# Will this change to a Trainium2 kernel pass its check?

The kernel runs 3 model parts in a row (whispd, granmoe, helium) on the 8 cores of one Trainium2 chip. It is written with Tile and Bass and kept as a source tree under src/, which a build step joins into one file. The check builds it, runs it in the instruction-level simulator with the race detector on, and compares the outputs with a reference. The source before the change passes.

## The change

~~~diff
--- a/src/schedule.py
+++ b/src/schedule.py
@@ -39,63 +39,67 @@
 def self_attention(k, index):
     t = k.t
     wait(k, k.pe, ("consts.pool", 1), ("consts.dve", 2))
+    warm.spin(k, 30, bank=3)
     norms.statistics(k, index)
     norms.normalize(k)
+    cross_kv.turned(k, 0, index)
+    cross_kv.lifted(k, 0)
     norms.first_gains(k)
     qkv.seed(k)
     biases.keys(k)
     norms.turn_in(k)
+    cross_kv.product_keys(k, 0, index)
+    cross_kv.keys_copied(k, 0)
+    cross_kv.product_values(k, 0, index)
+    cross_kv.values_copied(k, 0)
     qkv.queries(k, index)
     qkv.keys(k, index)
-    cross_kv.turned(k, 0, index)
-    cross_kv.lifted(k, 0)
+    qkv.values(k, index)
     self_attn.scores(k)
     self_attn.maxima(k)
     consts.below_keys(k, 0, 3)
-    qkv.values(k, index)
     self_attn.rows(k)
     biases.values(k)
     self_attn.shift(k)
-    cross_kv.product_keys(k, 0, index)
-    self_attn.mix(k)
-    cross_kv.keys_copied(k, 0)
     cross_kv.turned(k, 1, index)
     cross_kv.lifted(k, 1)
-    cross_kv.product_values(k, 0, index)
-    cross_kv.values_copied(k, 0)
+    self_attn.mix(k)
+    warm.spin(k, 8, bank=2)
     self_attn.turned(k)
     out_proj.gather(k, "heads", t.mix_t, t.mix_all, ("self.dve", 7))
     source_tiles(k, index)
     out_proj.project(k, "heads", index, "wo", 2, t.mix_all)
 def source_tiles(k, index):
-    for i in range(1, 5):
+    for i in range(1, 4):
         cross_kv.turned(k, i + 1, index)
         cross_kv.lifted(k, i + 1)
         cross_kv.product_keys(k, i, index)
         cross_kv.keys_copied(k, i)
         cross_kv.product_values(k, i, index)
         cross_kv.values_copied(k, i)
+        if i == 1:
+            consts.below_keys(k, 3, 7)
         if i == 2:
-            consts.below_keys(k, 3, 7)
             out_proj.seed_x(k, index)
-        if i == 3:
-            cross_kv.piece(k, 0)
-            consts.below_keys(k, 7, 12)
+    cross_kv.turned(k, 5, index)
+    cross_kv.lifted(k, 5)
+    cross_kv.piece(k, 0)
+    consts.below_keys(k, 7, 12)
     norms.other_gains(k)
 def cross_attention(k, index):
     t = k.t
+    cross_kv.product_keys(k, 4, index)
+    cross_kv.product_values(k, 4, index)
+    cross_q.seed(k)
+    norms.before_cross(k)
+    cross_kv.keys_copied(k, 4)
+    cross_kv.values_copied(k, 4)
     cross_kv.product_keys(k, 5, index)
+    cross_q.emit(k, index)
     cross_kv.product_values(k, 5, index)
-    cross_q.seed(k)
-    wait(k, k.pe, ("kv.vals", 5))
-    warm.spin(k, 6, bank=3)
-    norms.before_cross(k)
     cross_kv.keys_copied(k, 5)
     cross_kv.values_copied(k, 5)
     cross_kv.piece(k, 1)
-    cross_q.emit(k, index)
-    wait(k, k.pe, ("kv.keys", 10))
-    warm.spin(k, 8, bank=6)
     cross_attn.emit(k, lambda: out_proj.seed_bias(k))
     cross_attn.finish(k)
     out_proj.gather(k, "heads2", t.mix_t2, t.mix_all2, ("cross.mix_t", 1))
--- a/src/whispd/cross_kv.py
+++ b/src/whispd/cross_kv.py
@@ -9,7 +9,7 @@
 OWN = 6
 PIECES = ((0, 4), (4, 6))
 KEYS = (6, 5)
-VALUES = (3, 2, 3, 2, 3, 7)
+VALUES = (3, 2, 3, 2, 7, 7)
 def values(t, i):
     return t.values_c[:, i, 0 : HEADS * WIDE].rearrange("p (h e) -> p h e", h=HEADS)
 def turned(k, i, index):
@@ -34,7 +34,7 @@
     t, mem_t = k.t, k.t.mem_t[:, i % 2]
     if i == 0:
         need(k, k.pe, index, "wcv.0")
-    wait(k, k.pe, ("kv.vals", max(i - 1, 0)))
+    wait(k, k.pe, ("kv.vals", 5 if i == 5 else max(i - 1, 0)), ("kv.mem_t", 6 if i == 4 else i + 1))
     chain(k.pe, k.ps[VALUES[i]][:, 0:192], [(mem_t[:, c, :], t.wcv[:, c, :]) for c in range(6)], opens=True).then_inc(k.sem("kv.pv"), 1)
 def keys_copied(k, i):
     wait(k, k.dve, ("kv.pk", i + 1), ("bias.dve", 2))
--- a/src/whispd/loads.py
+++ b/src/whispd/loads.py
@@ -27,12 +27,12 @@
     mem = [Load(f"mem.{a}", k.t.mem[:, a:b, :], mem[:, a:b, :]) for a, b in ((0, 1), (1, 3), (3, 6))]
     return [
         Load("x", k.t.x[:], k.ins["whispd_x"].rearrange("(p r) d -> r p d", p=2)),
+        mem[0],
+        *_rows(k, "wck", "w_ck"),
+        *_rows(k, "wcv", "w_cv"),
         *_rows(k, "wq", "w_q"),
         *_rows(k, "wk", "w_k"),
         *_rows(k, "wv", "w_v"),
-        mem[0],
-        *_rows(k, "wck", "w_ck"),
-        *_rows(k, "wcv", "w_cv"),
         *mem[1:],
         *_rows(k, "wo", "w_o", 2),
         *_rows(k, "wcq", "w_cq"),
--- a/src/whispd/norms.py
+++ b/src/whispd/norms.py
@@ -28,6 +28,7 @@
     k.dve.wait_ge(k.sem("gains.dve"), 2)
     k.act.wait_ge(k.sem("gains.dve"), 2)
 def before_cross(k):
+    wait(k, k.pe, ("kv.vals", 4))
     prenorm.residual(k, "ln_c", residual(k, "heads"), _of(k, c.GAIN_C), _of(k, c.BIAS_C), 2, k.t.h_t[:, :, 0:96])
 def before_mlp(k):
     prenorm.residual(k, "ln_m", residual(k, "heads2"), _of(k, c.GAIN_M), _of(k, c.BIAS_M), 2, k.t.h_t[:, :, 0:96])
--- a/src/whispd/qkv.py
+++ b/src/whispd/qkv.py
@@ -35,6 +35,7 @@
 def values(k, index):
     t, pe, bank = k.t, k.pe, k.ps[3]
     need(k, pe, index, "wv.0")
+    wait(k, pe, ("kv.vals", 1))
     for j in range(2):
         last = chain(pe, bank[0:ROWS, j * 192 : j * 192 + 192], [(t.h_t[:, c, j * 96 : j * 96 + 96], t.wv[:, c, :]) for c in range(6)], opens=j == 0)
     last.then_inc(k.sem("qkv.pe"), 1)
~~~

## Review

Nothing has been printed yet except the change, which moves source-tile work of cross_kv, reorders loads and changes PSUM bank choices. This call asks which files src/ holds, so that the definitions behind the moved calls can be opened.

~~~text
$ wc -l src/*
    1 src/NAME
  206 src/build.py
   35 src/common/arena.py
   33 src/common/consts.py
   22 src/common/context.py
   49 src/common/exchange.py
   15 src/common/kinds.py
    9 src/common/matmul.py
    3 src/common/order.py
   14 src/common/plan.py
   58 src/common/prenorm.py
   14 src/common/routes.py
   15 src/common/softmax.py
   20 src/common/stream.py
    6 src/common/tables.py
    6 src/common/transpose.py
    7 src/common/vectors.py
    3 src/common/warm.py
   40 src/granmoe/combine.py
    9 src/granmoe/config.py
   65 src/granmoe/experts.py
   18 src/granmoe/fold.py
   26 src/granmoe/loads.py
   35 src/granmoe/plan.py
   48 src/granmoe/tokens.py
   53 src/helium/attend.py
   34 src/helium/cache.py
   11 src/helium/config.py
   25 src/helium/loads.py
   28 src/helium/output.py
   48 src/helium/plan.py
   44 src/helium/qkv.py
   28 src/helium/tokens.py
   24 src/main.py
  158 src/schedule.py
   29 src/whispd/biases.py
   13 src/whispd/config.py
   90 src/whispd/cross_attn.py
   53 src/whispd/cross_kv.py
   22 src/whispd/cross_q.py
   34 src/whispd/handover.py
   42 src/whispd/loads.py
   47 src/whispd/mlp.py
   33 src/whispd/norms.py
   31 src/whispd/out_proj.py
   62 src/whispd/plan.py
   42 src/whispd/qkv.py
   66 src/whispd/self_attn.py
 1774 total
~~~

Nothing about cross_kv beyond the hunks of the change is printed yet. This call asks how each function of src/whispd/cross_kv.py waits, which banks it uses and which semaphores it increments.

~~~text
$ cat -n src/whispd/cross_kv.py | sed -n '1,80p'
1	from src.common import exchange
2	from src.common.matmul import chain
3	from src.common.order import wait
4	from src.common.stream import need
5	from src.common.transpose import turn
6	from src.whispd import biases
7	from src.whispd.config import E, HEADS, WIDE
8	from src.whispd.qkv import pair_and_third
9	OWN = 6
10	PIECES = ((0, 4), (4, 6))
11	KEYS = (6, 5)
12	VALUES = (3, 2, 3, 2, 3, 7)
13	def values(t, i):
14	    return t.values_c[:, i, 0 : HEADS * WIDE].rearrange("p (h e) -> p h e", h=HEADS)
15	def turned(k, i, index):
16	    t = k.t
17	    need(k, k.pe, index, f"mem.{(0, 1, 1, 3, 3, 3)[i]}")
18	    wait(k, k.pe, ("kv.mem_t", i))
19	    turn(k.pe, [(k.pb[7][:, c * 128 : c * 128 + 128], t.mem[:, i, c:768:6]) for c in range(6)], t.ident).then_inc(k.sem("kv.turned"), 1)
20	def lifted(k, i):
21	    t = k.t
22	    wait(k, k.act, ("kv.turned", i + 1), ("kv.pv", max(i - 1, 0)))
23	    k.act.copy(out=t.mem_t[:, i % 2], in_=k.pb[7][:, 0:768].rearrange("p (c r) -> p c r", c=6)).then_inc(k.sem("kv.mem_t"), 1)
24	def product_keys(k, i, index):
25	    t, ps, mem_t = k.t, k.ps[KEYS[i % 2]], k.t.mem_t[:, i % 2]
26	    if i == 0:
27	        need(k, k.pe, index, "wck.0")
28	        wait(k, k.pe, ("bias.dve", 2))
29	    wait(k, k.pe, ("kv.keys", max(2 * i - 2, 0)), ("kv.mem_t", i + 1))
30	    for n, (out, cols) in enumerate(pair_and_third(ps, 128)):
31	        last = chain(k.pe, out, [(t.wck[:, c, cols], mem_t[:, c, :]) for c in range(6)], opens=n == 0)
32	    last.then_inc(k.sem("kv.pk"), 1)
33	def product_values(k, i, index):
34	    t, mem_t = k.t, k.t.mem_t[:, i % 2]
35	    if i == 0:
36	        need(k, k.pe, index, "wcv.0")
37	    wait(k, k.pe, ("kv.vals", max(i - 1, 0)))
38	    chain(k.pe, k.ps[VALUES[i]][:, 0:192], [(mem_t[:, c, :], t.wcv[:, c, :]) for c in range(6)], opens=True).then_inc(k.sem("kv.pv"), 1)
39	def keys_copied(k, i):
40	    wait(k, k.dve, ("kv.pk", i + 1), ("bias.dve", 2))
41	    biases.keys_out(k, k.t.keys_c[0:E, i], k.ps[KEYS[i % 2]], 0, 128, k.sem("kv.keys"))
42	def values_copied(k, i):
43	    wait(k, k.act, ("kv.pv", i + 1))
44	    by_head = k.ps[VALUES[i]][:, 0:192].rearrange("r (h e) -> r h e", h=HEADS)
45	    k.act.copy(out=values(k.t, i)[:, :, 0:E], in_=by_head).then_inc(k.sem("kv.vals"), 1)
46	def piece(k, n):
47	    t, (lo, hi) = k.t, PIECES[n]
48	    wait(k, k.pool, ("kv.keys", 2 * hi), ("kv.vals", hi))
49	    flat = lambda ap: ap.rearrange("p i h e -> p (i h e)")
50	    exchange.across_halves(k, f"kv.in{n}", [
51	        (flat(t.keys_c[0:E, OWN + lo : OWN + hi]), flat(t.keys_c[0:E, lo:hi])),
52	        tuple(t.values_c[:, a + lo : a + hi].rearrange("p i w -> p (i w)") for a in (OWN, 0)),
53	    ])
~~~

The lines showed 53 lines of src/whispd/cross_kv.py: banks 6 and 5 for keys, bank 7 for turning, VALUES for values, and mem_t alternates by i modulo 2. Hazards to check: bank 3 shared between kv values and qkv; bank 7 after VALUES[4]. Which banks does src/whispd/qkv.py write for queries, keys and values, and behind which waits?

~~~text
$ cat -n src/whispd/qkv.py | sed -n '1,42p'
1	from src.common.kinds import ds
2	from src.common.matmul import chain, row
3	from src.common.order import wait
4	from src.common.prenorm import ORDER, ready
5	from src.common.stream import need
6	from src.whispd import biases
7	from src.whispd.config import B_Q, E, ROWS
8	def pair_and_third(bank, n):
9	    return ((bank[:, 0:n], slice(0, 2 * E)), (bank[0:E, n : 2 * n], slice(2 * E, 3 * E)))
10	def seed(k):
11	    wait(k, k.pe, ("vec.keys", 48))
12	    for i, (out, cols) in enumerate(pair_and_third(k.ps[4], ROWS)):
13	        row(k.pe, out, k.t.rows[0:1, B_Q + cols.start : B_Q + cols.stop], k.t.ones[0:1, 0:ROWS], opens=i == 0)
14	def queries(k, index):
15	    t, act, bank = k.t, k.sem("qkv.act"), k.ps[4]
16	    need(k, k.pe, index, "wq.0")
17	    mine = ds(k.at.pe_rows, ROWS)
18	    for out, cols in pair_and_third(bank, ROWS):
19	        for c in ORDER:
20	            if cols.start == 0:
21	                ready(k, k.pe, "ln_a", c)
22	            last = chain(k.pe, out, [(t.wq[:, c, cols], t.h_t[:, c, mine])])
23	    last.then_inc(k.sem("qkv.pe"), 1)
24	    k.act.wait_ge(k.sem("qkv.pe"), 1)
25	    k.act.copy(out=t.queries[0:E, 0:3:2, :], in_=bank[0:E, 0 : 2 * ROWS].rearrange("e (h q) -> e h q", h=2)).then_inc(act, 1)
26	    k.act.copy(out=t.queries[0:E, 1, :], in_=bank[E : 2 * E, 0:ROWS]).then_inc(act, 1)
27	def keys(k, index):
28	    t, pe = k.t, k.pe
29	    need(k, pe, index, "wk.0")
30	    for i, (out, cols) in enumerate(pair_and_third(k.ps[2], 2 * ROWS)):
31	        last = chain(pe, out, [(t.wk[:, c, cols], t.h_t[:, c, :]) for c in range(6)], opens=i == 0)
32	    last.then_inc(k.sem("qkv.pe"), 1)
33	    wait(k, k.dve, ("qkv.pe", 2), ("bias.dve", 2))
34	    biases.keys_out(k, t.keys[0:E], k.ps[2], 1, 2 * ROWS, k.sem("qkv.dve"))
35	def values(k, index):
36	    t, pe, bank = k.t, k.pe, k.ps[3]
37	    need(k, pe, index, "wv.0")
38	    for j in range(2):
39	        last = chain(pe, bank[0:ROWS, j * 192 : j * 192 + 192], [(t.h_t[:, c, j * 96 : j * 96 + 96], t.wv[:, c, :]) for c in range(6)], opens=j == 0)
40	    last.then_inc(k.sem("qkv.pe"), 1)
41	    k.act.wait_ge(k.sem("qkv.pe"), 3)
42	    k.act.copy(out=t.values[:, :, :, 0:E], in_=bank[0:ROWS, 0:384].rearrange("r (j h e) -> r j h e", j=2, h=3)).then_inc(k.sem("qkv.act"), 1)
~~~

keys_copied calls biases.keys_out, whose body was not shown. Which engine and semaphores do the functions of src/whispd/biases.py use?

~~~text
$ cat -n src/whispd/biases.py | sed -n '1,29p'
1	from src.common.kinds import ADD
2	from src.common.matmul import row
3	from src.common.order import wait
4	from src.whispd.config import B_CK, B_CV, B_K, B_V, E
5	def keys(k):
6	    t, dve, bank = k.t, k.dve, k.ps[6]
7	    for n, first in enumerate((B_CK, B_K)):
8	        for h in range(3):
9	            at, column = E if h == 1 else 0, 3 * n + h
10	            last = row(k.pe, bank[at : at + E, column : column + 1], t.rows[0:1, first + h * E : first + h * E + E], t.ones[0:1, 0:1], opens=column < 2)
11	    last.then_inc(k.sem("bias.pe"), 1)
12	    wait(k, dve, ("bias.pe", 1))
13	    by_head = bank[:, 0:6].rearrange("e (n h) -> e n h", n=2)
14	    for some, heads in ((slice(0, E), slice(0, 3, 2)), (slice(E, 2 * E), slice(1, 2))):
15	        dve.tensor_copy(out=t.k_bias[some, :, heads], in_=by_head[some, :, heads]).then_inc(k.sem("bias.dve"), 1)
16	def values(k):
17	    t, bank = k.t, k.ps[1]
18	    wait(k, k.pe, ("vec.values", 48))
19	    for n, first in enumerate((B_CV, B_V)):
20	        last = row(k.pe, bank[:, 192 * n : 192 * n + 192], t.ones[0:1, 0:128], t.rows[0:1, first : first + 192], opens=n == 0)
21	    last.then_inc(k.sem("bias.pe"), 1)
22	    wait(k, k.dve, ("bias.pe", 2))
23	    k.dve.tensor_copy(out=t.v_bias[:].rearrange("p n v -> p (n v)"), in_=bank[:, 0:384]).then_inc(k.sem("bias.dve"), 1)
24	def keys_out(k, out, bank, n, width, sem):
25	    t, dve = k.t, k.dve
26	    both = bank[0:E, 0 : 2 * width].rearrange("e (h r) -> e h r", h=2)
27	    wide = t.k_bias[0:E, n, 0:3:2].rearrange("e (h o) -> e h o", o=1).broadcast_to([E, 2, width])
28	    dve.tensor_tensor(out=out[:, 0:3:2, :], in0=both, in1=wide, op=ADD).then_inc(sem, 1)
29	    dve.tensor_scalar(out=out[:, 1, :], in0=bank[E : 2 * E, 0:width], scalar1=t.k_bias[E : 2 * E, n, 1:2], scalar2=None, op0=ADD).then_inc(sem, 1)
~~~

The schedule calls norms before and between the moved tiles, and its body was not shown. Which banks, engines and counts does src/whispd/norms.py use?

~~~text
$ cat -n src/whispd/norms.py | sed -n '1,33p'
1	from src.common import prenorm
2	from src.common.order import wait
3	from src.common.stream import need
4	from src.whispd import config as c
5	from src.whispd.out_proj import residual
6	def _of(k, first):
7	    return k.t.gains[:, first : first + 6]
8	def _tiles(k):
9	    return [[(k.t.x[:, i, lo : lo + 384], lo, []) for lo in (0, 384)] for i in range(2)]
10	def statistics(k, index):
11	    need(k, k.dve, index, "x")
12	    prenorm.statistics(k, "ln_a", _tiles(k))
13	def normalize(k):
14	    prenorm.normalize(k, "ln_a", _tiles(k))
15	def first_gains(k):
16	    t = k.t
17	    k.dve.wait_ge(k.sem("vec.gain"), 32)
18	    k.dve.tensor_copy(out=t.gains[:, 0:12], in_=t.gains_in[:, 0:12]).then_inc(k.sem("gains.dve"), 1)
19	def turn_in(k):
20	    t = k.t
21	    k.dve.wait_ge(k.sem("gains.dve"), 1)
22	    k.act.wait_ge(k.sem("gains.dve"), 1)
23	    ready = [[("ln_a.dve", 8 + 2 * i), ("consts.pool", 1)] for i in range(2)]
24	    prenorm.transposed(k, "ln_a", 2, _of(k, c.GAIN_A), _of(k, c.BIAS_A), 2, t.h_t, ready)
25	def other_gains(k):
26	    wait(k, k.dve, ("vec.cross", 48), ("vec.mlp", 80))
27	    k.dve.tensor_copy(out=k.t.gains[:, 12:36], in_=k.t.gains_in[:, 12:36]).then_inc(k.sem("gains.dve"), 1)
28	    k.dve.wait_ge(k.sem("gains.dve"), 2)
29	    k.act.wait_ge(k.sem("gains.dve"), 2)
30	def before_cross(k):
31	    prenorm.residual(k, "ln_c", residual(k, "heads"), _of(k, c.GAIN_C), _of(k, c.BIAS_C), 2, k.t.h_t[:, :, 0:96])
32	def before_mlp(k):
33	    prenorm.residual(k, "ln_m", residual(k, "heads2"), _of(k, c.GAIN_M), _of(k, c.BIAS_M), 2, k.t.h_t[:, :, 0:96])
~~~

norms.before_cross passes into prenorm.residual, seen in the change. Which PSUM banks and waits does src/common/prenorm.py have?

~~~text
$ cat -n src/common/prenorm.py | sed -n '1,58p'
1	from src.common.kinds import ADD, FN, MUL, SUB
2	from src.common.order import wait
3	from src.common.transpose import turn
4	EPS = 1e-5
5	def statistics(k, name, tiles):
6	    t, d = k.t, k.sem(name + ".dve")
7	    for i, tile in enumerate(tiles):
8	        for j, (src, _, waits) in enumerate(tile):
9	            wait(k, k.dve, *waits)
10	            k.dve.bn_stats(out=t.ln_stats[:, i, j, :], in_=src).then_inc(d, 1)
11	        k.dve.wait_ge(d, 3 * i + 2)
12	        k.dve.bn_aggr(out=t.ln_mean[:, i, :], in_=t.ln_stats[:, i].rearrange("p a b -> p (a b)")).then_inc(d, 1)
13	        rstd(k, name, i)
14	def rstd(k, name, i):
15	    t, a = k.t, k.sem(name + ".act")
16	    wait(k, k.act, (name + ".dve", 3 * i + 3))
17	    k.act.activation(out=t.ln_rstd[:, i : i + 1], in_=t.ln_mean[:, i, 1:2], func=FN.Ln, bias=EPS).then_inc(a, 1)
18	    k.act.wait_ge(a, 2 * i + 1)
19	    k.act.activation(out=t.ln_rstd[:, i : i + 1], in_=t.ln_rstd[:, i : i + 1], func=FN.Exp, scale=-0.5).then_inc(a, 1)
20	def normalize(k, name, tiles):
21	    t, d = k.t, k.sem(name + ".dve")
22	    for i, tile in enumerate(tiles):
23	        k.dve.wait_ge(k.sem(name + ".act"), 2 * i + 2)
24	        for src, first, _ in tile:
25	            xn = t.xn[:, i, first : first + src.shape[-1]]
26	            k.dve.tensor_scalar(out=xn, in0=src, scalar1=t.ln_mean[:, i, 0:1], scalar2=t.ln_rstd[:, i : i + 1], op0=SUB, op1=MUL).then_inc(d, 1)
27	def normalize_banks(k, name, tile):
28	    t, d = k.t, k.sem(name + ".dve")
29	    (one, _, _), (two, first, _) = tile
30	    k.dve.wait_ge(k.sem(name + ".act"), 2)
31	    k.dve.scalar_tensor_tensor(out=t.ln_shift[:], in0=t.ln_mean[:, 0, 0:1], scalar=-1.0, in1=t.ln_rstd[:, 0:1], op0=MUL, op1=MUL).then_inc(d, 1)
32	    k.dve.tensor_scalar(out=t.xn[:, 0, 0:first], in0=one, scalar1=t.ln_mean[:, 0, 0:1], scalar2=t.ln_rstd[:, 0:1], op0=SUB, op1=MUL).then_inc(d, 1)
33	    wait(k, k.act, (name + ".dve", 4))
34	    k.act.activation(out=t.xn[:, 0, first:768], in_=two, func=FN.Identity, scale=t.ln_rstd[:, 0:1], bias=t.ln_shift[:, 0:1]).then_inc(k.sem(name + ".act"), 1)
35	def transposed(k, name, m, gain, bias, bank, out, ready_at):
36	    t, rows = k.t, 96 * m
37	    for i in range(m):
38	        wait(k, k.pe, *ready_at[i])
39	        for part in (0, 1):
40	            dst = k.pb[bank + part]
41	            last = turn(k.pe, [(dst[:, c * rows + i * 96 : c * rows + i * 96 + 96], t.xn[:, i, 3 * part + c : 768 : 6]) for c in range(3)], t.ident)
42	            if i == m - 1:
43	                last.then_inc(k.sem(name + ".pe"), 1)
44	    k.dve.wait_ge(k.sem(name + ".pe"), 1)
45	    for c in range(3):
46	        src = k.pb[bank][:, c * rows : (c + 1) * rows]
47	        k.dve.tensor_scalar(out=out[:, c, :], in0=src, scalar1=gain[:, c : c + 1], scalar2=bias[:, c : c + 1], op0=MUL, op1=ADD).then_inc(k.sem(name + ".lo"), 1)
48	    k.act.wait_ge(k.sem(name + ".pe"), 2)
49	    for c in range(3, 6):
50	        src = k.pb[bank + 1][:, (c - 3) * rows : (c - 2) * rows]
51	        k.act.activation(out=out[:, c, :], in_=src, func=FN.Identity, scale=gain[:, c : c + 1], bias=bias[:, c : c + 1]).then_inc(k.sem(name + ".hi"), 1)
52	def residual(k, name, tile, gain, bias, bank, out):
53	    statistics(k, name, [tile])
54	    normalize_banks(k, name, tile)
55	    transposed(k, name, 1, gain, bias, bank, out, [[(name + ".dve", 5), (name + ".act", 3)]])
56	ORDER = (0, 3, 1, 4, 2, 5)
57	def ready(k, engine, name, c):
58	    engine.wait_ge(k.sem(name + (".lo" if c < 3 else ".hi")), c % 3 + 1)
~~~

The change reorders the list in src/whispd/loads.py. What is the complete list of loads and where do vectors stand?

~~~text
$ cat -n src/whispd/loads.py | sed -n '1,42p'
1	from src.common.stream import Load
2	from src.common.vectors import as_row, by_partition
3	from src.whispd import config as c
4	GAINS = {"g_a": c.GAIN_A, "b_a": c.BIAS_A, "g_c": c.GAIN_C, "b_c": c.BIAS_C, "g_m": c.GAIN_M, "b_m": c.BIAS_M}
5	ROWS = {"b_q": c.B_Q, "b_k": c.B_K, "b_v": c.B_V, "b_o": c.B_O, "b_ck": c.B_CK, "b_cv": c.B_CV, "b_cq": c.B_CQ, "b_co": c.B_CO, "b_up": c.B_UP, "b_down": c.B_DOWN}
6	def vector(k, name):
7	    src = k.ins["whispd_" + name]
8	    if name in GAINS:
9	        return k.t.gains_in[:, GAINS[name] : GAINS[name] + 6], by_partition(src[:], 6)
10	    return k.t.rows[0:1, ROWS[name] : ROWS[name] + src.shape[0]], as_row(src[:])
11	GROUPS = {
12	    "gain": ("g_a", "b_a"),
13	    "keys": ("b_q", "b_ck", "b_k"),
14	    "values": ("b_cv", "b_v", "b_o"),
15	    "cross": ("g_c", "b_c", "b_cq"),
16	    "mlp": ("b_co", "g_m", "b_m", "b_up", "b_down"),
17	}
18	def group(k, name):
19	    return [vector(k, v) for v in GROUPS[name]]
20	def _rows(k, dst, name, pieces=1, after=(), trickle=False):
21	    w, src, n = getattr(k.t, dst), k.ins["whispd_" + name].rearrange("(p c) n -> p c n", c=6), 6 // pieces
22	    return [Load(f"{dst}.{i}", w[:, n * i : n * i + n, :], src[:, n * i : n * i + n, :], after if i == 0 else (), trickle) for i in range(pieces)]
23	def weights(k):
24	    mem = k.ins["whispd_mem"].rearrange("(p i) d -> p i d", p=128)
25	    down = k.ins["whispd_w_down"].rearrange("(m p) n -> p m n", p=128)
26	    down = [Load(f"wdown.{m}", k.t.wdown[:, m, :], down[:, m, :], trickle=True) for m in range(6)]
27	    mem = [Load(f"mem.{a}", k.t.mem[:, a:b, :], mem[:, a:b, :]) for a, b in ((0, 1), (1, 3), (3, 6))]
28	    return [
29	        Load("x", k.t.x[:], k.ins["whispd_x"].rearrange("(p r) d -> r p d", p=2)),
30	        *_rows(k, "wq", "w_q"),
31	        *_rows(k, "wk", "w_k"),
32	        *_rows(k, "wv", "w_v"),
33	        mem[0],
34	        *_rows(k, "wck", "w_ck"),
35	        *_rows(k, "wcv", "w_cv"),
36	        *mem[1:],
37	        *_rows(k, "wo", "w_o", 2),
38	        *_rows(k, "wcq", "w_cq"),
39	        *_rows(k, "wco", "w_co", 6, trickle=True),
40	        *_rows(k, "wup", "w_up", 6, trickle=True),
41	        *down,
42	    ]
~~~

Hazard found: src/common/prenorm.py lines 48 to 51 read bank 3 on ACT, and the moved product_values(0) writes ps[3] with no wait on ln_a.hi. Are pb and ps views of the same bank, and does src/main.py add any ordering?

~~~text
$ cat -n src/main.py | sed -n '1,24p'
1	from src import schedule
2	from src.common import arena
3	from src.common import plan as shared
4	from src.common.context import Context
5	from src.granmoe import config as granmoe
6	from src.granmoe import plan as granmoe_plan
7	from src.helium import config as helium
8	from src.helium import plan as helium_plan
9	from src.whispd import config as whispd
10	from src.whispd import plan as whispd_plan
11	def input_shard_spec():
12	    return {**whispd.SPEC, **granmoe.SPEC, **helium.SPEC}
13	def tile_stack_whispd_granmoe_helium_kernel(tc, ins, outs):
14	    nc = tc.nc
15	    slab, banks = arena.slab(nc)
16	    with slab, banks as psum:
17	        k = Context(tc, ins, psum, shared.PLACES + whispd_plan.PLACES + granmoe_plan.PLACES + helium_plan.PLACES)
18	        with tc.tile_critical(name="stack", no_gpsimd_drain=True):
19	            schedule.emit(k)
20	        y0, y1, y2 = outs
21	        nc.sync.dma_start(out=y2[:, :], in_=k.t.y2[:].rearrange("b r c -> b (r c)"))
22	        nc.scalar.dma_start(out=y0[0:128, :], in_=k.t.y0[:])
23	        nc.sync.dma_start(out=y1[:, :], in_=k.t.y1[:])
24	        nc.scalar.dma_start(out=y0[128:192, :], in_=k.t.y0_rest[:])
~~~

Whether the unordered read and write of bank 3 fires depends on how the detector judges order. Which files of lib/concourse speak of a race detector and its rule?

~~~text
$ grep -rnE '[Rr]ace.?(detect|cond)|happens.before|vector.clock|detect_race' lib/concourse
(library or docs, not printed)
~~~

The grep in lib/concourse pointed to lib/concourse/race_detector.pyi from line 2 on, and src/main.py line 18 puts the whole schedule in one critical section. What rule of order does race_detector.pyi state?

~~~text
$ grep -rnE . lib/concourse/race_detector.pyi
(library or docs, not printed)
~~~

src/main.py line 15 takes the banks from src/common/arena.py. Do pb and ps of the same index share the same bytes there?

~~~text
$ cat -n src/common/arena.py | sed -n '1,35p'
1	import math
2	from types import SimpleNamespace
3	from concourse import mybir
4	from src.common.kinds import BF16, F32, width
5	FIRST, END = 16512, 229344
6	REGIONS = {}
7	_at = 0
8	for _name, _size in (("stream", 59904), ("experts", 98304), ("consts", 12800), ("state", 41824)):
9	    REGIONS[_name] = (_at, _size)
10	    _at += _size
11	assert FIRST + _at <= END, FIRST + _at
12	def lay(region, start, rows):
13	    out, at = [], start
14	    for name, shape, dtype in rows:
15	        size = math.prod(shape[1:]) * width(dtype)
16	        out.append((name, shape, dtype, region, at))
17	        at += -(-size // 32) * 32
18	    assert at <= REGIONS[region][1], (region, start, at)
19	    return out, at
20	def place(nc, placings):
21	    t = SimpleNamespace()
22	    for name, shape, dtype, region, at in placings:
23	        tensor = nc.alloc_sbuf_tensor_at(name, list(shape), dtype, offset=FIRST + REGIONS[region][0] + at)
24	        setattr(t, name, tensor)
25	    return t
26	def banks(psum):
27	    wide = psum[:, :].bitcast(BF16)
28	    f32 = [psum[:, 512 * b : 512 * (b + 1)] for b in range(8)]
29	    b16 = [wide[:, 1024 * b : 1024 * (b + 1)] for b in range(8)]
30	    return f32, b16
31	def slab(nc):
32	    return (
33	        nc.sbuf_tensor("slab", [128, END - FIRST], mybir.dt.uint8),
34	        nc.psum_tensor("banks", [128, 8 * 512], F32),
35	    )
~~~

Whether tile_critical adds waits among raw instructions decides if the missing wait on ln_a.hi can be supplied by Tile. What do the docs say of critical sections in the Tile page?

~~~text
$ grep -rnE 'tile_critical|[Cc]ritical section' docs/trainium-docs/programming-models/02-tile.md
(library or docs, not printed)
~~~

src/common/arena.py lines 26 to 30 make ps[3] and pb[3] one bank; the detector's stub treats it as a race when two engines use one bank inside one quadrant of 32 partitions without an order between them; the Tile page says that Tile puts no waits between the instructions in the body of a critical section. Bank 3 therefore stays unguarded for tile 0.

## Verdict

1. The change puts product_values(0) before qkv.queries, after norms.turn_in, product_keys(0) and keys_copied(0).
2. VALUES[0] is 3, so PE writes ps[3]. turn_in fills pb[2] and pb[3] (prenorm.py 39-41), and ACT reads pb[3] for c = 3 to 5 (48-51), raising ln_a.hi. arena.py 26-30 makes pb[3] and ps[3] one bank.
3. Before, queries stood ahead, and its ready calls made PE wait for ln_a.lo and ln_a.hi up to 3 (qkv.py 21, prenorm.py 58).
4. Now PE waits for bias.dve 2, kv.mem_t 1, kv.keys 0, kv.vals 0 and loads. kv.mem_t 1 comes from lifted(0), ahead of the ACT reads; bias.dve 2 comes ahead of the ln_a.lo work. The loads have no after. Nothing orders the ACT reads before the write: the hazard fires.
5. Closed: bank 6 by bias.dve 2; qkv.values on bank 3 by kv.vals 1; bank 7 for tile 4 by kv.mem_t 6, for tile 5 by kv.vals 5; before_cross on banks 2 and 3 by kv.vals 4.
6. Deadlock: lifted(5) needs kv.pv 4, emitted earlier; kv.vals 5 comes from values_copied(4), ahead of cross_q.emit. No cycle found.
7. The weightiest risk is bank 3, a data race.

Forecast: data race.

## The check

~~~text
tile_stack_whispd_granmoe_helium.py: 46 modules, 1621 lines
E   concourse.bass_interp.WorkerRaceCondition: Worker process crashed during simulation: 1 (exit code 1), 2 (exit code 1), 3 (exit code 1), 4 (exit code 1), 5 (exit code 1), 6 (exit code 1), 7 (exit code 1), 8 (exit code 1)
E   Worker 1 raised bass_rust.PsumBankConflict: PSUM bank conflict (core 0): PE WRITE(banks) and the earlier Activation READ(banks) both use PSUM bank 3, partitions 0-31, and nothing orders them: the earlier instruction is Activation instruction #7 and engine PE is only synchronized with Activation instructions through #5. Two engines may not access one 2048-byte PSUM bank within the same 32-partition quadrant at the same time, reads included and whether or not their bytes overlap (here partitions 0-127 on Activation and 0-127 on PE): the bank is one single-ported RAM per partition and the hardware does not arbitrate. On trn2 the NEFF runs to completion and NRT reports TRAINIUM_NC_ERROR_TYPE_PSUM_COLLISION (NRT_EXEC_COMPLETED_WITH_ERR, code 1004), a colliding read can return corrupted data and a colliding Activation or DVE write is mostly dropped; measured for every pairing of a PE write, an Activation read or write and a DVE read or write in one block, clean across quadrants and across banks. Order the two with a semaphore wait, or put them on different banks. (neuron-cc's scheduler
E   Prior Instruction I-594 : ACT Activation out=[dt.bfloat16@timed_kernel/h_t_122_set+768:[[1152, 128], [1, 192]]] in=[dt.bfloat16@banks_set+3264:[[8192, 128], [1, 192]], dt.float32@timed_kernel/gains_117_set+10:[[36, 128], [1, 1]], dt.float32@timed_kernel/gains_117_set+4:[[36, 128], [1, 1]], 0] func=ActivationFunctionType.Identity  update:S[ln_a.hi]++1 layer=timed_kernel
E   Current Instruction I-619 :  PE Matmult wait:S[kv.mem_t]>=1 out=[dt.float32@banks_set+1536:[[4096, 128], [1, 192]]] in=[dt.bfloat16@timed_kernel/wcv_109_set:[[1152, 128], [1, 192]], dt.bfloat16@timed_kernel/mem_t_140_set:[[1536, 128], [1, 128]]] start_tensor_calc=True stop_tensor_calc=False tile_size=(128, 128) tile_position=(0, 0)  layer=timed_kernel
E   Prior READ AP: PhysicalAccessPattern(ap=[[8192, 128], [1, 192]], offset=3264, dtype=dt.bfloat16, dynamic_ap_info=None, memref='banks', memsetref='banks_set', shape_register=None, bass_ap=None)
E   Current WRITE AP: PhysicalAccessPattern(ap=[[4096, 128], [1, 192]], offset=1536, dtype=dt.float32, dynamic_ap_info=None, memref='banks', memsetref='banks_set', shape_register=None, bass_ap=None)
E   Prior Instruction Traceback:
E     File "test_sim_stack_whispd_granmoe_helium.py", line 1161, in test_tile_stack_whispd_granmoe_helium
E       _rtest()
E     File "test_sim_stack_whispd_granmoe_helium.py", line 867, in test_tile_stack_whispd_granmoe_helium
E       _ret = tile_stack_whispd_granmoe_helium_kernel(tc, ins, outs)
E     File "src/main.py:19, in tile_stack_whispd_granmoe_helium_kernel
E       schedule__emit(k)
E     File "src/schedule.py:17, in schedule__emit
E       schedule__whispd(k, index)
E     File "src/schedule.py:36, in schedule__whispd
E       schedule__self_attention(k, index)
E     File "src/schedule.py:50, in schedule__self_attention
E       whispd_norms__turn_in(k)
E     File "src/whispd/norms.py:24, in whispd_norms__turn_in
E       common_prenorm__transposed(k, "ln_a", 2, whispd_norms___of(k, whispd_config__GAIN_A), whispd_norms___of(k, whispd_config__BIAS_A), 2, t.h_t, ready)
E     File "src/common/prenorm.py:51, in common_prenorm__transposed
E       k.act.activation(out=out[:, c, :], in_=src, func=common_kinds__FN.Identity, scale=gain[:, c : c + 1], bias=bias[:, c : c + 1]).then_inc(k.sem(name + ".hi"), 1)
E   Current Instruction Traceback:
E     File "test_sim_stack_whispd_granmoe_helium.py", line 1161, in test_tile_stack_whispd_granmoe_helium
E       _rtest()
E     File "test_sim_stack_whispd_granmoe_helium.py", line 867, in test_tile_stack_whispd_granmoe_helium
E       _ret = tile_stack_whispd_granmoe_helium_kernel(tc, ins, outs)
E     File "src/main.py:19, in tile_stack_whispd_granmoe_helium_kernel
E       schedule__emit(k)
E     File "src/schedule.py:17, in schedule__emit
E       schedule__whispd(k, index)
E     File "src/schedule.py:36, in schedule__whispd
E       schedule__self_attention(k, index)
E     File "src/schedule.py:53, in schedule__self_attention
E       whispd_cross_kv__product_values(k, 0, index)
E     File "src/whispd/cross_kv.py:38, in whispd_cross_kv__product_values
E       common_matmul__chain(k.pe, k.ps[whispd_cross_kv__VALUES[i]][:, 0:192], [(mem_t[:, c, :], t.wcv[:, c, :]) for c in range(6)], opens=True).then_inc(k.sem("kv.pv"), 1)
E     File "src/common/matmul.py:4, in common_matmul__chain
E       last = pe.matmul(out, lhsT=lhs_t, rhs=rhs, start=opens and i == 0, stop=i == len(pairs) - 1, skip_group_check=True)
E   (The other workers' errors are in this exception's `raised`, and on stderr.)
1 failed
~~~

## Finding the cause

The check reported the PSUM bank 3 conflict between the ACT read at src/common/prenorm.py line 51 and the PE write at src/whispd/cross_kv.py line 38. Does a wait for ln_a.hi 3 ahead of tile 0's write let the changed kernel pass?

The message names PE's write to PSUM bank 3 (I-619, cross_kv.py line 38) against Activation's earlier read of it (I-594, prenorm.py line 51, increment of ln_a.hi). VALUES[0] is 3, and norms.turn_in leaves transposed halves in bank 3 that ACT reads in three activations. The change to src/schedule.py placed product_values(0) after turn_in and before qkv.queries, whose ready calls (qkv.py line 21) had made PE wait for all three ln_a.hi increments. The waits left ahead of the write, bias.dve 2, kv.mem_t 1 and the loads, do not follow those reads: kv.mem_t 1 is raised by lifted(0), which ACT issues before them. PE may therefore write bank 3 while ACT still reads it.

~~~diff
--- a/src/whispd/cross_kv.py
+++ b/src/whispd/cross_kv.py
@@ -34,6 +34,7 @@
     t, mem_t = k.t, k.t.mem_t[:, i % 2]
     if i == 0:
         need(k, k.pe, index, "wcv.0")
+        wait(k, k.pe, ("ln_a.hi", 3))
     wait(k, k.pe, ("kv.vals", 5 if i == 5 else max(i - 1, 0)), ("kv.mem_t", 6 if i == 4 else i + 1))
     chain(k.pe, k.ps[VALUES[i]][:, 0:192], [(mem_t[:, c, :], t.wcv[:, c, :]) for c in range(6)], opens=True).then_inc(k.sem("kv.pv"), 1)
 def keys_copied(k, i):
~~~

PE then writes bank 3 for tile 0 only after the third ACT read has finished. The ACT reads depend on the transposes and gains, not on this product, so no cycle arises, and the kernel likely passes with the moved order kept.

~~~text
tile_stack_whispd_granmoe_helium.py: 46 modules, 1622 lines
Relative error of output 0 in the simulator: 4.685e-03
Relative error of output 1 in the simulator: 5.063e-03
Relative error of output 2 in the simulator: 6.052e-03
1 passed
~~~

## Why

The change to src/schedule.py moved cross_kv.product_values(0) ahead of qkv.queries. That product writes PSUM bank 3, because VALUES[0] is 3, while norms.turn_in has ACT read bank 3 in three activations that raise ln_a.hi (src/common/prenorm.py line 51). Before the change, the ready calls in qkv.queries made PE wait for ln_a.hi 3 first. The moved write waited for kv.mem_t 1, which lifted(0) raises ahead of those reads on ACT. The check stopped with PsumBankConflict, naming the ACT read and the PE write. Adding only a wait for ln_a.hi 3 before the write made the kernel pass.

In these runs, tile 0's write to bank 3 failed where no wait on PE followed ACT's last ln_a read of it, and held where PE had waited for ln_a.hi 3, in qkv.queries or product_values.

Read before the verdict: src/whispd/cross_kv.py:1-80, src/whispd/qkv.py:1-42, src/whispd/biases.py:1-29, src/whispd/norms.py:1-33, src/common/prenorm.py:1-58, src/whispd/loads.py:1-42, src/main.py:1-24, src/common/arena.py:1-35.
